# Will this change to a Trainium2 kernel pass its check?

The kernel runs 4 model parts in a row (eva02, gmlpl, whispd, pythia410) on the 8 cores of one Trainium2 chip. It is written with Tile and Bass and kept as a source tree under src/, which a build step joins into one file. The check builds it, runs it in the instruction-level simulator with the race detector on, and compares the outputs with a reference. The source before the change passes.

## The change

~~~diff
--- a/src/common/interleave.py
+++ b/src/common/interleave.py
@@ -60,10 +60,13 @@
             if self.open is None:
                 self.open = left[0]
             self.step()
-    def chain(self, steps):
+    def chain(self, steps, then=None):
         for what in steps:
             if isinstance(what, Wait):
                 self.spend(what)
-            else:
-                self.now += what
+                continue
+            self.now += what
+            if then:
+                then()
+                then = None
 
--- a/src/common/kit.py
+++ b/src/common/kit.py
@@ -13,10 +13,13 @@
     fill: object = None
     ropes: object = None
     mem: object = None
+    gates: dict = field(default_factory=dict)
     vecs: dict = field(default_factory=dict)
     @property
     def nc(self):
         return self.tc.nc
+    def gate(self, stage, ins):
+        self.gates.setdefault(stage, ins)
     def buf(self, name):
         return self.arena.get(name)
 
--- a/src/common/matmul.py
+++ b/src/common/matmul.py
@@ -1,8 +1,10 @@
 from src.common.dims import ACT, ALU
 def chain(kit, out, pairs, tile_position=None, start=True, stop=True):
-    pairs = list(pairs)
+    pairs, first = list(pairs), None
     for i, (lhsT, rhs) in enumerate(pairs):
-        kit.nc.tensor.matmul(out, lhsT, rhs, start=start and i == 0, stop=stop and i == len(pairs) - 1, tile_position=tile_position)
+        ins = kit.nc.tensor.matmul(out, lhsT, rhs, start=start and i == 0, stop=stop and i == len(pairs) - 1, tile_position=tile_position)
+        first = first or ins
+    return first
 def copy_out(kit, engine, out, ps):
     if engine == "act":
         kit.nc.scalar.copy(out, ps)
--- a/src/common/reduce.py
+++ b/src/common/reduce.py
@@ -4,6 +4,5 @@
 def add_up(kit, ps, every, turn, biases, ones):
     nc = kit.nc
     terms = [(turn, every[:, r, :]) for r in range(CORES)] + [(ones, b) for b in biases]
-    for i, (lhsT, rhs) in enumerate(terms):
-        nc.tensor.matmul(ps, lhsT, rhs, start=i == 0, stop=i == len(terms) - 1)
+    return [nc.tensor.matmul(ps, lhsT, rhs, start=i == 0, stop=i == len(terms) - 1) for i, (lhsT, rhs) in enumerate(terms)][0]
 
--- a/src/common/tokens.py
+++ b/src/common/tokens.py
@@ -6,15 +6,9 @@
     def one(i, at):
         lhsT, rhs, first, last = terms[i]
         base = LOW * (i % 2)
-        nc.tensor.matmul(ps[base : base + own, at], lhsT, rhs[:, at], start=first, stop=last, tile_position=(0, base), skip_group_check=True)
-    if halves_last:
-        for at in cols:
-            for i in range(len(terms)):
-                one(i, at)
-    else:
-        for i in range(len(terms)):
-            for at in cols:
-                one(i, at)
+        return nc.tensor.matmul(ps[base : base + own, at], lhsT, rhs[:, at], start=first, stop=last, tile_position=(0, base), skip_group_check=True)
+    order = [(i, at) for at in cols for i in range(len(terms))] if halves_last else [(i, at) for i in range(len(terms)) for at in cols]
+    return [one(i, at) for i, at in order][0]
 def added(kit, out, x, ps, own, tmp, cols):
     for at in cols:
         kit.nc.vector.tensor_tensor(out=tmp[:own, at], in0=x[:, at], in1=ps[:own, at], op=ALU.add)
--- a/src/eva02/down.py
+++ b/src/eva02/down.py
@@ -14,7 +14,8 @@
         raw, hg = kit.buf(f"eva02.hidall.{x}#{t}"), kit.buf(f"eva02.hg.{x}#{t}")
         nc.vector.tensor_tensor(out=hg[:], in0=raw[:, :, :own], in1=gains[:, :, t].unsqueeze(2).to_broadcast([HP, CORES, own]), op=ALU.mult)
         for r in range(CORES):
-            nc.tensor.matmul(gram[:], raw[:, r, :own], raw[:, r, :], start=t == 0 and r == 0, stop=t == HT - 1 and r == CORES - 1)
+            ins = nc.tensor.matmul(gram[:], raw[:, r, :own], raw[:, r, :], start=t == 0 and r == 0, stop=t == HT - 1 and r == CORES - 1)
+            kit.gate(f"e.down.{x}", ins)
         yield Work(0.5)
         if t == HT - 1:
             mv = statistics(kit, gram, own)
--- a/src/eva02/mix.py
+++ b/src/eva02/mix.py
@@ -9,7 +9,8 @@
     mixall, wo, x1, n2, h2T = kit.buf(f"eva02.mixall.{x}"), kit.buf("eva02.wo"), *(kit.buf(f"eva02.{n}.{x}") for n in ("xb", "n2", "h2T"))
     yield Wait(3.0)
     ps = kit.arena.bank(bank, [128, D], FP32, "wo")
-    tokens.products(kit, ps, own, HALVES, ((mixall[:, r, :], wo[:, r, :], r < 2, r >= CORES - 2) for r in range(CORES)), halves_last=True)
+    first = tokens.products(kit, ps, own, HALVES, ((mixall[:, r, :], wo[:, r, :], r < 2, r >= CORES - 2) for r in range(CORES)), halves_last=True)
+    kit.gate(f"e.mix.{x}", first)
     yield Work(2.2)
     tokens.added(kit, x1[:], x1[:], ps, own, x1, HALVES)
     mv = norm.row_stats(kit, x1[:], own, D, EPS)
--- a/src/eva02/mlp.py
+++ b/src/eva02/mlp.py
@@ -14,7 +14,8 @@
         for half in range(2):
             for i, ps in enumerate((gate, up)):
                 out = ps[:].rearrange("p (r j) -> p r j", j=own)
-                chain(kit, out, ((w[i][:, 4 * half + c, cols], h2[half][:, :, c, :]) for c in range(CH // 2)), start=half == 0, stop=half == 1)
+                first = chain(kit, out, ((w[i][:, 4 * half + c, cols], h2[half][:, :, c, :]) for c in range(CH // 2)), start=half == 0, stop=half == 1)
+                kit.gate(f"e.mlp.{x}", first)
                 yield Work(4 * n / 1950)
         sg = sgs.take()
         nc.scalar.activation(sg[:], gate[:], ACT.Silu, bias=kit.vecs["eva02.b_gate"][:, t : t + 1])
--- a/src/gmlpl/gate.py
+++ b/src/gmlpl/gate.py
@@ -26,7 +26,8 @@
         out = ps[m][:, t0 - part.t0 :] if i >= part.source and part.t0 else ps[m][:]
         cols = slice(t0 if i >= part.source and part.t0 else part.t0, part.t0 + n)
         lhsT = kit.buf(f"gmlpl.vn.{i}")[:rows, 128 * m : 128 * m + 128]
-        nc.tensor.matmul(out, lhsT, wT[:rows, i, cols], start=i == 0, stop=True, skip_group_check=True)
+        ins = nc.tensor.matmul(out, lhsT, wT[:rows, i, cols], start=i == 0, stop=True, skip_group_check=True)
+        kit.gate(f"g.gate.{x}", ins)
     def gate(m):
         at = slice(part.t0, part.t0 + n)
         nc.vector.scalar_tensor_tensor(out=side[:], in0=ps[m][:], scalar=kit.vecs["gmlpl.g_s"][:, m : m + 1], in1=term[:, m, at], op0=ALU.mult, op1=ALU.add)
--- a/src/gmlpl/inproj.py
+++ b/src/gmlpl/inproj.py
@@ -22,7 +22,8 @@
     yield Wait(4.0)
     for i, (s0, rows) in enumerate(sources):
         ps, at = banks.take([rows, CHANNELS], FP32, "v"), s0 - part.t0
-        chain(kit, ps[:], [(ROWS.ones(kit, rows), kit.vecs["gmlpl.b_v"])] + [(flat[:, c, at : at + rows], wv[:, c, :]) for c in range(CH)])
+        first = chain(kit, ps[:], [(ROWS.ones(kit, rows), kit.vecs["gmlpl.b_v"])] + [(flat[:, c, at : at + rows], wv[:, c, :]) for c in range(CH)])
+        kit.gate(f"g.in.{x}", first)
         nc.scalar.activation(vg[:rows, i, :], ps[:], ACT.Gelu_apprx_tanh)
         nc.vector.bn_stats(out=stats[:rows, i, :], in_=vg[:rows, i, :])
         yield Work(1.4)
--- a/src/gmlpl/out.py
+++ b/src/gmlpl/out.py
@@ -27,7 +27,8 @@
     total = kit.buf(f"gmlpl.sum.{o}")
     ps = kit.arena.bank(bank, [out.rows, SLICE], FP32, "gsum")
     ident, ones = kit.consts.ident[: out.rows, : out.rows], ROWS.ones(kit, out.rows)
-    reduce.add_up(kit, ps[:], kit.buf(f"gmlpl.partall.{o}"), ident, [kit.vecs["gmlpl.b_out"]], ones)
+    first = reduce.add_up(kit, ps[:], kit.buf(f"gmlpl.partall.{o}"), ident, [kit.vecs["gmlpl.b_out"]], ones)
+    kit.gate(f"g.out.{o}", first)
     copy_out(kit, "act", total[:], ps[:])
     yield Work(0.7)
 
--- a/src/schedule.py
+++ b/src/schedule.py
@@ -93,53 +93,54 @@
     kit.stream.pump("eva02.wup")
     vectors(kit)
     BLOCKS.turn(kit, 7)
-    kit.stream.pump("eva02.wdown#5")
     rest = {"r.attend": e_attend.run(kit, pr), "r.mix": e_mix.run(kit, pr, 4, 6, 2)}
     rest |= {"r.mlp": e_mlp.run(kit, pr, Banks(kit.arena, 4, 4), 6.0), "r.down": e_down.run(kit, pr, 4, 6, 4.0)}
     fill.add("rest", *(marked(*item) for item in rest.items()))
     fill.chain(e_attend.run(kit, pb))
     enter(kit, "e.mix")
     fill.chain(e_mix.run(kit, pb, 0, 2, 2))
+    kit.stream.pump("eva02.wdown#1", kit.gates["e.mix.b"])
     enter(kit, "e.mlp")
-    kit.stream.pump("gmlpl.wpos")
+    fill.chain(e_mlp.run(kit, pb, Banks(kit.arena, 0, 4), 4.0), lambda: kit.stream.pump("gmlpl.wpos", kit.gates["e.mlp.b"]))
     g_prep.lower(kit)
     fill.add("terms", e_terms.run(kit, 6, 7))
-    fill.chain(e_mlp.run(kit, pb, Banks(kit.arena, 0, 4), 4.0))
     fill.add("spatial", g_prep.turn(kit, Banks(kit.arena, 6, 2)), g_prep.terms(kit, Banks(kit.arena, 6, 2)))
     fill.finish("terms")
     enter(kit, "e.down")
-    fill.chain(e_down.run(kit, pb, 0, 2, 3.0))
+    fill.chain(e_down.run(kit, pb, 0, 2, 1.0))
+    w_prep.send_memory(kit)
     kit.wires.gather(y0[:, 0:64, :], kit.buf("eva02.y.b")[:], "R p f -> S R p f")
     fill.add("mask", w_prep.causal(kit, 6))
     fill.finish("spatial")
     fill.reach("r.attend")
     enter(kit, "g.in")
     g_plan.COLS.widen(kit)
-    kit.stream.pump("gmlpl.wu")
+    kit.stream.pump("gmlpl.wu", kit.gates["e.down.b"])
     fill.chain(g_inproj.gather(kit, Banks(kit.arena, 2, 2)))
     fill.chain(g_inproj.side_half(kit, gb, Banks(kit.arena, 0, 2), g_config.SOURCES[:2]))
     fill.chain(g_inproj.gate_half(kit, gb, Banks(kit.arena, 2, 2)))
     fill.reach("r.mix")
     enter(kit, "g.gate")
-    kit.stream.pump("whispd.wcv")
+    kit.stream.pump("whispd.wcv", kit.gates["g.in.b"])
     fill.chain(g_gate.run(kit, gb, 0, 0.5, True))
     fill.reach("r.mlp")
     enter(kit, "g.out")
     g_prep.picks(kit)
     w_plan.COLS.widen(kit)
-    kit.stream.pump("whispd.wcq")
+    kit.stream.pump("whispd.wcq", kit.gates["g.gate.b"])
     fill.chain(g_out.run(kit, g_config.ODD, 0, 3.5))
     kit.wires.gather(kit.buf("whispd.x")[:].rearrange("p (r f) -> p r f", f=g_config.SLICE), kit.buf("gmlpl.sum.odd")[:], "R p f -> S p R f")
     fill.finish("rest")
     enter(kit, "w.self")
     w_prep.compact(kit)
     fill.add("source", w_prep.source(kit, 6))
-    kit.stream.pump("whispd.wdown")
+    kit.stream.pump("whispd.wo2", kit.gates["g.out.odd"])
     kit.consts.turned_rows(kit)
     fill.finish("mask")
     kit.wires.gather(y0[:, 64:80, :], kit.buf("eva02.y.r")[:], "R p f -> S R p f")
     fill.chain(w_self.run(kit))
     fill.finish("source")
+    kit.stream.pump("whispd.wdown", kit.gates["w.heads.q"])
     fill.add("gmlp", g_inproj.side_half(kit, gc, Banks(kit.arena, 6, 2), g_config.SOURCES[2:]), g_inproj.gate_half(kit, gc, Banks(kit.arena, 6, 2)), g_gate.run(kit, gc, 6, 3.0, False), *(g_out.run(kit, o, 6, 4.0) for o in g_config.OTHERS))
     results.split_rows(kit, kit.outs[0], y0, [(row, 0, 8, j0, n) for part, base in ((pb, 0), (pr, 64)) for row, n, j in part.pieces for j0 in [base + j]])
     enter(kit, "w.cross")
--- a/src/whispd/common.py
+++ b/src/whispd/common.py
@@ -21,7 +21,8 @@
         for i in range(2):
             at = slot(kit, i)
             lhsT, rhs = (w[:, c, at], hT[:, c, :]) if c < CH else (bias[:, at], HEAD_ROWS.ones(kit, N))
-            nc.tensor.matmul(ps[HD * i : HD * i + HD, :], lhsT, rhs, start=c == 0, stop=c == CH, skip_group_check=True)
+            ins = nc.tensor.matmul(ps[HD * i : HD * i + HD, :], lhsT, rhs, start=c == 0, stop=c == CH, skip_group_check=True)
+            kit.gate("w.heads." + name, ins)
     copy_out(kit, engine, out[:], ps[:])
 def divided(kit, mixT, out, sums):
     inv = kit.buf("whispd.inv")
@@ -35,6 +36,7 @@
     for j in range(CORES // 2):
         for lhsT, rhs in ((every[:, 2 * j, :], w[:, j, :]), (every[:HD, 2 * j + 1, :], w2[:, j, :])):
             for at in COLS:
-                nc.tensor.matmul(ps[:, at], lhsT, rhs[:, at], start=False, stop=j == CORES // 2 - 1 and lhsT.shape[0] == HD)
+                ins = nc.tensor.matmul(ps[:, at], lhsT, rhs[:, at], start=False, stop=j == CORES // 2 - 1 and lhsT.shape[0] == HD)
+                kit.gate(f"w.proj.{bias.offset}", ins)
     nc.vector.tensor_tensor(out=out, in0=x, in1=ps[:, :D], op=ALU.add)
 
--- a/src/whispd/plan.py
+++ b/src/whispd/plan.py
@@ -21,7 +21,7 @@
     heads = [("w" + n, (P, CH, TRIO), BF16, "g.in" if n in ("ck", "cv") else "g.out", "w.self" if n in ("ck", "cv") else "w.self" if n in "qkv" else "w.cross") for n in ("q", "k", "v", "cq", "ck", "cv")]
     one = heads + [
         ("mem", (96, 2, D), BF16, "boot", "e.attend"),
-        ("memT", (P, CH, PART), BF16, "boot", "e.mix"),
+        ("memT", (P, CH, PART), BF16, "boot", "e.down"),
         ("wcv2", (P, CH, P), BF16, "w.self", "w.self"),
         ("bcv2", (1, P), BF16, "w.self", "w.self"),
         ("ckT", (P, MEM), BF16, "w.self", "w.cross"),
--- a/src/whispd/prep.py
+++ b/src/whispd/prep.py
@@ -14,7 +14,8 @@
             kit.nc.tensor.transpose(ps[:, c, :], mem[:, half, c::CH], kit.consts.ident[:96, :96])
         copy_out(kit, "act" if half else "dve", memT[:, :, 96 * half : 96 * half + 96], ps[:])
         yield Work(0.9)
-    kit.wires.gather(kit.mem[:, :, :, :], memT[:], "R p c m -> S R p c m")
+def send_memory(kit):
+    kit.wires.gather(kit.mem[:, :, :, :], kit.buf("whispd.memT")[:], "R p c m -> S R p c m")
 def compact(kit):
     for i in range(2):
         at, to = common.slot(kit, i), slice(HD * i, HD * i + HD)
~~~

## Review

The diff gives stream.pump a second argument and moves the pumped names, for example eva02.wdown#5 to eva02.wdown#1 in src/schedule.py. Where is pump defined, and which lines across src/ call it or name the stream?

~~~text
$ grep -rnE 'pump\(|Stream|stream\b|\.gate\(|gates' src
src/gmlpl/load.py:3:def stream(kit):
src/gmlpl/load.py:5:        kit.stream.add("gmlpl." + name, lambda: [(kit.buf("gmlpl." + name)[:], src)])
src/schedule.py:7:from src.common.stream import Stream
src/schedule.py:50:        kit.stream = Stream(kit)
src/schedule.py:69:    kit.stream.now(kit.nc.sync, ["vec.rows"], BLOCKS.moves(kit))
src/schedule.py:71:    for load in (e_load.stream, g_load.stream, w_load.stream, p_load.stream):
src/schedule.py:74:    sp, load = kit.nc.sync, kit.stream.now
src/schedule.py:93:    kit.stream.pump("eva02.wup")
src/schedule.py:96:    kit.stream.pump("eva02.wdown#5")
src/schedule.py:104:    kit.stream.pump("gmlpl.wpos")
src/schedule.py:118:    kit.stream.pump("gmlpl.wu")
src/schedule.py:124:    kit.stream.pump("whispd.wcv")
src/schedule.py:130:    kit.stream.pump("whispd.wcq")
src/schedule.py:137:    kit.stream.pump("whispd.wdown")
src/schedule.py:162:    kit.stream.pump("pythia410.wdown")
src/common/kit.py:12:    stream: object = None
src/common/stream.py:3:class Stream:
src/common/stream.py:17:    def pump(self, last, gate=None):
src/common/consts.py:40:            kit.stream.now(dma, ["c." + name], [(flat, src[:, :])])
src/whispd/load.py:4:    kit.stream.now(kit.nc.sync, ["whispd.mem"], [(tile[:], kit.ins["whispd_mem"].rearrange("(t p) d -> p t d", p=96))])
src/whispd/load.py:5:def stream(kit):
src/whispd/load.py:7:        kit.stream.add("whispd." + name, lambda: [(kit.buf("whispd." + name)[:], src)])
src/pythia410/load.py:5:def stream(kit):
src/pythia410/load.py:6:    add, ins = kit.stream.add, kit.ins
src/eva02/load.py:5:    sp, act, ins, load = kit.nc.sync, kit.nc.scalar, kit.ins, kit.stream.now
src/eva02/load.py:17:    sp, ins, load = kit.nc.sync, kit.ins, kit.stream.now
src/eva02/load.py:23:def stream(kit):
src/eva02/load.py:25:        kit.stream.add(name, lambda: [(kit.buf(name)[:], src)])
~~~

The grep put the definition at src/common/stream.py:17 with an existing gate=None parameter, and listed the eight pump calls in src/schedule.py. What does pump do with gate, on which queue do the loads go, and what happens when the name is not found?

~~~text
$ cat -n src/common/stream.py | sed -n '1,50p'
1	from concourse import mybir
2	TURNS = 20
3	class Stream:
4	    def __init__(self, kit):
5	        self.kit, self.loads, self.count = kit, [], 0
6	        self.sems = [kit.tc.alloc_semaphore(f"load{i}") for i in range(TURNS)]
7	    def now(self, engine, names, moves):
8	        kit, sem = self.kit, self.sems[self.count % TURNS]
9	        self.count += 1
10	        tiles, moves = [kit.buf(n) for n in names], list(moves)
11	        with kit.tc.tile_critical(name=f"load_{self.count}", done={(sem, 16 * len(moves)): tiles}):
12	            with kit.nc.allow_non_contiguous_dma(reason="a few values a partition"):
13	                for dst, src in moves:
14	                    engine.dma_start(out=dst, in_=src).then_inc(sem, 16)
15	    def add(self, name, moves):
16	        self.loads.append((name, moves))
17	    def pump(self, last, gate=None):
18	        assert any(name == last for name, _ in self.loads), last
19	        if gate is not None:
20	            nop, dep = self.kit.nc.sync.nop(), mybir.DependencyInfo(mybir.DependencyClass.Sync, mybir.DependencyReason.DATA)
21	            self.kit.tc.add_manual_dep(nop.ins, gate.ins.name, dep, reason="weights beside compute")
22	        while self.loads:
23	            name, moves = self.loads.pop(0)
24	            self.now(self.kit.nc.sync, [name], moves())
25	            if name == last:
26	                return
~~~

Lines 2-26 of src/common/stream.py answer: pump asserts that the name is still listed, puts a nop on nc.sync that depends on the gate if one is given, then issues loads in list order, with semaphores reused every 20 loads. In src/schedule.py, whose hunks move pumps, what phases surround the first pumps?

~~~text
$ cat -n src/schedule.py | sed -n '28,107p'
28	from src.pythia410 import out as p_out
29	from src.pythia410 import plan as p_plan
30	from src.pythia410 import prep as p_prep
31	from src.pythia410 import qkv as p_qkv
32	from src.vectors import BLOCKS
33	from src.whispd import cross_attn as w_cross
34	from src.whispd import load as w_load
35	from src.whispd import mlp as w_mlp
36	from src.whispd import plan as w_plan
37	from src.whispd import prep as w_prep
38	from src.whispd import self_attn as w_self
39	STAGES = (
40	    "boot", "e.qkv", "e.attend", "e.mix", "e.mlp", "e.down", "g.in", "g.gate", "g.out",
41	    "w.self", "w.cross", "w.mlp", "p.attend", "p.out", "end",
42	)
43	def run(tc, ins, outs):
44	    landing = e_plan.landing() + g_plan.landing() + w_plan.landing() + p_plan.landing()
45	    bufs = consts.plan("boot", "end") + Rows.plan() + BLOCKS.plan() + landing + e_plan.bufs() + g_plan.bufs() + w_plan.bufs() + p_plan.bufs()
46	    with ExitStack() as stack:
47	        plan = stack.enter_context(arena.opened(tc, bufs, STAGES))
48	        small = stack.enter_context(tc.tile_pool(name="small", bufs=6))
49	        kit = Kit(tc, ins, outs, plan, small, pid=tc.nc.partition_id(), fill=Fillers())
50	        kit.stream = Stream(kit)
51	        kit.fill.idle = lambda us: warm.idle(kit, us)
52	        y0 = tc.nc.dram_tensor("y0_all", [CORES, 80, e_config.D], BF16)
53	        y1 = tc.nc.dram_tensor("y1_all", [416, CORES, g_config.SLICE], BF16)
54	        kit.mem = tc.nc.dram_tensor("mem_all", [CORES, 128, 6, 192], BF16)
55	        dsts = [kit.buf(b.name)[:] for b in landing] + [y0[:, :, :], y1[:, :, :], kit.mem[:, :, :, :]]
56	        kit.wires = stack.enter_context(exchange.opened(tc, dsts, 48))
57	        stack.enter_context(tc.manual_schedule())
58	        begin(kit)
59	        layers(kit, y0, y1)
60	def enter(kit, stage):
61	    kit.arena.now = stage
62	def begin(kit):
63	    kit.consts = consts.Consts(kit)
64	    kit.consts.warm(kit)
65	    warm.idle(kit, 5.0)
66	    e_load.first(kit)
67	    w_load.memory(kit)
68	    kit.nc.gpsimd.memset(kit.buf("vec.rows")[:], 0.0)
69	    kit.stream.now(kit.nc.sync, ["vec.rows"], BLOCKS.moves(kit))
70	    e_load.owned(kit)
71	    for load in (e_load.stream, g_load.stream, w_load.stream, p_load.stream):
72	        load(kit)
73	def vectors(kit):
74	    sp, load = kit.nc.sync, kit.stream.now
75	    load(sp, ["rows"], [*e_plan.ROWS.moves(kit), *g_plan.ROWS.moves(kit), *w_plan.HEAD_ROWS.moves(kit), *w_plan.ROWS.moves(kit), *p_plan.ROWS.moves(kit)])
76	    load(sp, ["gmlpl.cols"], g_plan.COLS.moves(kit))
77	    load(sp, ["whispd.cols"], w_plan.COLS.moves(kit))
78	    load(sp, ["pythia410.cols"], p_plan.COLS.moves(kit))
79	    load(sp, ["pythia410.angle"], p_load.angles(kit))
80	def layers(kit, y0, y1):
81	    fill, pb, pr = kit.fill, e_config.PART_B, e_config.PART_R
82	    gb, gc = g_config.PART_B, g_config.PART_C
83	    kit.ropes = Ring(kit.arena, "eva02.rope", 4)
84	    enter(kit, "e.qkv")
85	    fill.chain(e_qkv.run(kit))
86	    e_boot.blanks(kit)
87	    e_plan.COLS.widen(kit)
88	    e_boot.residuals(kit)
89	    fill.add("q", e_qkv.rest_of_q(kit))
90	    fill.add("turn", w_prep.turn_memory(kit, 6))
91	    fill.finish("q", "turn")
92	    enter(kit, "e.attend")
93	    kit.stream.pump("eva02.wup")
94	    vectors(kit)
95	    BLOCKS.turn(kit, 7)
96	    kit.stream.pump("eva02.wdown#5")
97	    rest = {"r.attend": e_attend.run(kit, pr), "r.mix": e_mix.run(kit, pr, 4, 6, 2)}
98	    rest |= {"r.mlp": e_mlp.run(kit, pr, Banks(kit.arena, 4, 4), 6.0), "r.down": e_down.run(kit, pr, 4, 6, 4.0)}
99	    fill.add("rest", *(marked(*item) for item in rest.items()))
100	    fill.chain(e_attend.run(kit, pb))
101	    enter(kit, "e.mix")
102	    fill.chain(e_mix.run(kit, pb, 0, 2, 2))
103	    enter(kit, "e.mlp")
104	    kit.stream.pump("gmlpl.wpos")
105	    g_prep.lower(kit)
106	    fill.add("terms", e_terms.run(kit, 6, 7))
107	    fill.chain(e_mlp.run(kit, pb, Banks(kit.arena, 0, 4), 4.0))
~~~

The grep over src/ placed the stream function of src/eva02 in src/eva02/load.py at line 23. In which order are the eva02 weights listed, and does eva02.wdown#1 exist before #5?

~~~text
$ cat -n src/eva02/load.py | sed -n '1,40p'
1	from concourse import bass
2	from src.eva02.config import CH, D, HP, HT, KT, PARTS
3	from src.eva02.plan import COLS, FIRST
4	def first(kit):
5	    sp, act, ins, load = kit.nc.sync, kit.nc.scalar, kit.ins, kit.stream.now
6	    cs = kit.buf("eva02.cs")
7	    for i in range(KT):
8	        load(sp, [f"eva02.x#{i}"], [(kit.buf(f"eva02.x#{i}")[:], ins["eva02_x"][128 * i : 128 * i + 128, :])])
9	    kit.consts.load(kit, act)
10	    load(act, ["eva02.cs"], [(cs[:, :, 32 * i : 32 * i + 32], ins[f"eva02_{key}"].rearrange("(t p) f -> p t f", p=128)) for i, key in enumerate(("cos", "sin"))])
11	    for key in "kvq":
12	        load(act, ["eva02.w" + key], [(kit.buf("eva02.w" + key)[:], ins[f"eva02_w_{key}"].rearrange("(p c) n -> p c n", c=CH))])
13	    load(sp, ["eva02.first.cols"], FIRST.moves(kit))
14	    row = kit.buf("eva02.bqkv")
15	    load(sp, ["eva02.bqkv"], [(row[:, i, :], ins["eva02_b_" + n].rearrange("(o n) -> o n", o=1)) for i, n in enumerate("qkv")])
16	def owned(kit):
17	    sp, ins, load = kit.nc.sync, kit.ins, kit.stream.now
18	    for part in PARTS:
19	        xo = kit.buf(f"eva02.xo.{part.name}")
20	        load(sp, [f"eva02.xo.{part.name}"], [(xo[row : row + n, :], ins["eva02_x"][bass.ds(kit.pid * n + t0, n), :]) for t0, n, row in part.pieces])
21	    load(sp, ["eva02.bo"], [(kit.buf("eva02.bo")[:], ins["eva02_b_o"].rearrange("(o n) -> o n", o=1).to_broadcast([64, D]))])
22	    load(sp, ["eva02.cols"], COLS.moves(kit))
23	def stream(kit):
24	    def whole(name, src):
25	        kit.stream.add(name, lambda: [(kit.buf(name)[:], src)])
26	    ins = kit.ins
27	    whole("eva02.wo", ins["eva02_w_o"].rearrange("(k p) n -> p k n", p=128))
28	    for key in ("gate", "up"):
29	        whole("eva02.w" + key, ins[f"eva02_w_{key}"].rearrange("(p c) n -> p c n", c=CH))
30	    src = ins["eva02_w_down"].rearrange("(r t p) n -> p t r n", t=HT, p=HP)
31	    for k in range(2 * HT):
32	        whole(f"eva02.wdown#{k}", src[:, k // 2, 4 * (k % 2) : 4 * (k % 2) + 4, :])
~~~

src/eva02/load.py lines 27-32 list wo, wgate, wup and then wdown#0 to wdown#(2*HT-1), so #1 precedes #5 if HT is 3 or more. The diff moves a pump into chain's new then argument; how does src/common/interleave.py order fillers, waits and that callback?

~~~text
$ cat -n src/common/interleave.py | sed -n '1,68p'
1	from dataclasses import dataclass, field
2	class Work(float):
3	    pass
4	class Wait(float):
5	    pass
6	class Mark(str):
7	    pass
8	def marked(name, steps):
9	    yield from steps
10	    yield Mark(name)
11	@dataclass
12	class Filler:
13	    name: str
14	    steps: object
15	    ready: float = 0.0
16	@dataclass
17	class Fillers:
18	    now: float = 0.0
19	    queue: list = field(default_factory=list)
20	    open: object = None
21	    marks: set = field(default_factory=set)
22	    idle: object = None
23	    def add(self, name, *stages):
24	        self.queue.append(Filler(name, (what for steps in stages for what in steps), self.now))
25	    def step(self):
26	        f = self.open
27	        try:
28	            what = next(f.steps)
29	        except StopIteration:
30	            self.queue.remove(f)
31	            self.open = None
32	            return
33	        if isinstance(what, Mark):
34	            self.marks.add(what)
35	        elif isinstance(what, Wait):
36	            f.ready, self.open = self.now + what, None
37	        else:
38	            self.now += what
39	    def reach(self, mark):
40	        while mark not in self.marks:
41	            if self.open is None:
42	                self.open = next((f for f in self.queue if f.ready <= self.now), None)
43	            if self.open is None:
44	                self.now = min(f.ready for f in self.queue)
45	                continue
46	            self.step()
47	    def spend(self, us):
48	        end = self.now + us
49	        while self.now < end:
50	            if self.open is None:
51	                self.open = next((f for f in self.queue if f.ready <= self.now), None)
52	            if self.open is None:
53	                until = min([end, *(f.ready for f in self.queue)])
54	                self.idle(until - self.now)
55	                self.now = until
56	                continue
57	            self.step()
58	    def finish(self, *names):
59	        while left := [f for f in self.queue if f.name in names]:
60	            if self.open is None:
61	                self.open = left[0]
62	            self.step()
63	    def chain(self, steps):
64	        for what in steps:
65	            if isinstance(what, Wait):
66	                self.spend(what)
67	            else:
68	                self.now += what
~~~

The same hunk of src/schedule.py lines 104-107 adds the terms filler only after the MLP chain instead of before it. Which lines of src/eva02/terms.py read or write which tiles and banks, and does the new position change what they read?

~~~text
$ cat -n src/eva02/terms.py | sed -n '1,40p'
1	from concourse import bass
2	from src.common.dims import ALU, FP32, P
3	from src.common.interleave import Wait, Work
4	from src.eva02.config import D, HCH, HT
5	from src.vectors import BLOCKS
6	HALVES = (slice(0, 512), slice(512, D))
7	ROWS = 64
8	def run(kit, bank, spread_bank):
9	    nc = kit.nc
10	    w = [kit.buf(f"eva02.wdown#{i}") for i in range(6)]
11	    own, two, every = (kit.buf("eva02." + n) for n in ("own12", "two12", "all12"))
12	    at = BLOCKS.at["eva02.g_hid"][0]
13	    gb = kit.buf("vec.cols16")[:112, at : at + 2 * HCH]
14	    ps = kit.arena.bank(bank, [2, P], FP32, "s12")
15	    for k in range(HCH):
16	        r, t = k // HT, k % HT
17	        nc.tensor.matmul(ps[:], gb[:, k::HCH], w[2 * t + r // 4][:, r % 4, bass.ds(kit.pid * P, P)], start=k == 0, stop=k == HCH - 1)
18	    nc.vector.tensor_copy(two[:, 0, :], ps[:])
19	    nc.vector.tensor_tensor(out=own[:], in0=ps[:], in1=two[:, 0, :], op=ALU.subtract)
20	    nc.vector.tensor_copy(two[:, 1, :], own[:])
21	    kit.wires.gather(every[:], two[:], "R p i f -> S p i R f")
22	    yield Work(2.0)
23	    yield Wait(4.0)
24	    sums = [every[:, i].rearrange("p r f -> p (r f)") for i in range(2)]
25	    for i, out in enumerate((kit.buf("eva02.s1"), kit.buf("eva02.s2"))):
26	        pick = kit.consts.ident[0:2, i : i + 1].to_broadcast([2, ROWS])
27	        for at in HALVES:
28	            ps = kit.arena.bank(spread_bank, [ROWS, 512], FP32, "spread")
29	            nc.tensor.matmul(ps[:], pick, sums[0][:, at], start=True, stop=False)
30	            nc.tensor.matmul(ps[:], pick, sums[1][:, at], start=False, stop=i == 0)
31	            if i == 1:
32	                nc.tensor.matmul(ps[:], kit.consts.ones[0:1, :ROWS], kit.vecs["eva02.b_down"][0:1, at], start=False, stop=True)
33	            nc.scalar.copy(out[:, at], ps[:])
34	            yield Work(0.7)
~~~

Lines 60-68 of src/common/interleave.py and src/eva02/terms.py lines 10-33 answer: finish opens a filler regardless of ready, and terms reads wdown#0-#5 and gathers two12 into all12. Hazards: (a) memT sharing bytes until e.down; (b) all12 landing late; (c) weights used before their new pump; (d) a missing gate key; (e) the nop blocking nc.sync; (f) gather order; (g) banks 6-7. What lifetimes decide a and b?

~~~text
$ grep -rnE 'memT|12"|12\b.*"e\.|heads\(|"s1"|"s2"|wdown|kit\.mem\b|y0_all|"wo2|wcv2|\("w(u|v|pos|o|o2|cq|cv|up|co|co2)"|def landing|def bufs|def (get|bank|opened|gather|take)' src
src/gmlpl/inproj.py:7:def gather(kit, turn_banks):
src/gmlpl/plan.py:23:def bufs():
src/gmlpl/plan.py:26:        ("wu", (P, CH, CHANNELS), BF16, "g.in", c),
src/gmlpl/plan.py:27:        ("wv", (P, CH, CHANNELS), BF16, "g.in", c),
src/gmlpl/plan.py:31:        ("wpos", (P, 4, N), BF16, "e.mlp", "e.down"),
src/gmlpl/plan.py:51:def landing():
src/gmlpl/load.py:7:    whole("wpos", ins["gmlpl_w_pos0"].rearrange("(t p) s -> p t s", p=128))
src/gmlpl/load.py:9:    for name, at in (("wv", HID), ("wu", 0)):
src/schedule.py:52:        y0 = tc.nc.dram_tensor("y0_all", [CORES, 80, e_config.D], BF16)
src/schedule.py:54:        kit.mem = tc.nc.dram_tensor("mem_all", [CORES, 128, 6, 192], BF16)
src/schedule.py:55:        dsts = [kit.buf(b.name)[:] for b in landing] + [y0[:, :, :], y1[:, :, :], kit.mem[:, :, :, :]]
src/schedule.py:96:    kit.stream.pump("eva02.wdown#5")
src/schedule.py:137:    kit.stream.pump("whispd.wdown")
src/schedule.py:162:    kit.stream.pump("pythia410.wdown")
src/common/arena.py:60:    def get(self, name):
src/common/arena.py:73:    def bank(self, bank, shape, dtype, name):
src/common/arena.py:79:    def take(self, shape, dtype, name):
src/common/arena.py:86:    def take(self):
src/common/arena.py:93:def opened(tc, bufs, stages):
src/common/exchange.py:10:    def gather(self, dst, src, pattern):
src/common/exchange.py:15:def opened(tc, dsts, sends):
src/whispd/mlp.py:11:    wup, wdown = kit.buf("whispd.wup"), kit.buf("whispd.wdown")
src/whispd/mlp.py:20:            nc.tensor.matmul(ps[:, at], hid[:, t, :], wdown[:, t, at], start=t == 0, stop=t == HT - 1)
src/whispd/plan.py:20:def bufs():
src/whispd/plan.py:24:        ("memT", (P, CH, PART), BF16, "boot", "e.mix"),
src/whispd/plan.py:25:        ("wcv2", (P, CH, P), BF16, "w.self", "w.self"),
src/whispd/plan.py:29:        ("wo", (P, 4, D), BF16, "w.self", "w.cross"),
src/whispd/plan.py:30:        ("wo2", (HD, 4, D), BF16, "w.self", "w.cross"),
src/whispd/plan.py:31:        ("wco", (P, 4, D), BF16, "w.self", "w.mlp"),
src/whispd/plan.py:32:        ("wco2", (HD, 4, D), BF16, "w.self", "w.mlp"),
src/whispd/plan.py:33:        ("wup", (P, CH, HID), BF16, "w.self", "w.mlp"),
src/whispd/plan.py:34:        ("wdown", (P, HT, D), BF16, "w.self", "w.mlp"),
src/whispd/plan.py:54:def landing():
src/whispd/load.py:11:    for n in ("wo", "wco"):
src/whispd/load.py:15:    whole("wup", ins["whispd_w_up"].rearrange("(p c) n -> p c n", c=CH))
src/whispd/load.py:16:    whole("wdown", ins["whispd_w_down"].rearrange("(t p) n -> p t n", p=128))
src/whispd/prep.py:9:    mem, memT = kit.buf("whispd.mem"), kit.buf("whispd.memT")
src/whispd/prep.py:12:        ps = banks.take([P, CH, 96], BF16, "memT")
src/whispd/prep.py:15:        copy_out(kit, "act" if half else "dve", memT[:, :, 96 * half : 96 * half + 96], ps[:])
src/whispd/prep.py:17:    kit.wires.gather(kit.mem[:, :, :, :], memT[:], "R p c m -> S R p c m")
(66 lines in all)
~~~

src/whispd/plan.py:24 gave memT's old span of boot to e.mix, src/gmlpl/plan.py:31 put wpos in e.mlp to e.down, and src/whispd/prep.py:17 held the gather; all12's span and the gate names were not in the printed part. The get and bank definitions point to src/common/arena.py: how are addresses chosen, and does get check the stage?

~~~text
$ cat -n src/common/arena.py | sed -n '1,80p'
1	from contextlib import contextmanager
2	from dataclasses import dataclass
3	from concourse import bass
4	from src.common.dims import BANK, bytes_of
5	@dataclass(frozen=True)
6	class Buf:
7	    name: str
8	    shape: tuple
9	    dtype: object
10	    first: str
11	    last: str
12	def place(bufs, stages, limit):
13	    at = {s: i for i, s in enumerate(stages)}
14	    items = []
15	    for b in bufs:
16	        lo, hi = at[b.first], at[b.last]
17	        assert lo <= hi, b
18	        items.append((b.name, bytes_of(b.shape, b.dtype), lo, hi))
19	    assert len({n for n, *_ in items}) == len(items), "two buffers of one name"
20	    keys = (
21	        lambda i: (-i[1] * (1 + i[3] - i[2]), i[0]),
22	        lambda i: (-i[1], i[2], i[0]),
23	        lambda i: (i[2], -i[3], -i[1], i[0]),
24	        lambda i: (-(i[3] - i[2]), -i[1], i[0]),
25	    )
26	    worst = []
27	    for key in keys:
28	        order = sorted(items, key=key)
29	        for _ in range(40):
30	            out, top, late = lowest(order)
31	            if top <= limit:
32	                return out
33	            worst.append((top, late))
34	            order.remove(late)
35	            order.insert(0, late)
36	    raise AssertionError(f"SBUF plan: {min(worst)} for {limit}")
37	def lowest(order):
38	    put, out, top, late = [], {}, 0, None
39	    for item in order:
40	        name, size, lo, hi = item
41	        here = 0
42	        for o, e in sorted((o, o + s) for o, s, l, h in put if l <= hi and lo <= h):
43	            if here + size <= o:
44	                break
45	            here = max(here, e)
46	        put.append((here, size, lo, hi))
47	        out[name] = here
48	        if here + size > top:
49	            top, late = here + size, item
50	    return out, top, late
51	class Arena:
52	    def __init__(self, sbuf, psum, bufs, stages, limit):
53	        self.sbuf, self.psum = sbuf, psum
54	        self.bufs = {b.name: b for b in bufs}
55	        self.offsets = place(bufs, stages, limit)
56	        self.tiles = {}
57	        self.count = 0
58	        self.at = {s: i for i, s in enumerate(stages)}
59	        self.now = stages[0]
60	    def get(self, name):
61	        if name not in self.tiles:
62	            self.tiles[name] = self.fresh(name)
63	        self.check(name)
64	        return self.tiles[name]
65	    def check(self, name):
66	        b = self.bufs[name]
67	        assert self.at[b.first] <= self.at[self.now] <= self.at[b.last], f"{name} lives from {b.first} to {b.last}, not in {self.now}"
68	    def fresh(self, name):
69	        b = self.bufs[name]
70	        self.check(name)
71	        self.count += 1
72	        return self.sbuf.tile(list(b.shape), b.dtype, name=f"{name.replace('.', '_')}_{self.count}", offset=self.offsets[name])
73	    def bank(self, bank, shape, dtype, name):
74	        self.count += 1
75	        return self.psum.tile(list(shape), dtype, name=f"ps_{name}_{self.count}", offset=bank * BANK)
76	class Banks:
77	    def __init__(self, arena, first, turns, width=1):
78	        self.arena, self.first, self.turns, self.width, self.n = arena, first, turns, width, 0
79	    def take(self, shape, dtype, name):
80	        b = self.first + (self.n % self.turns) * self.width
~~~

The earlier grep named src/common/exchange.py:10-15 and src/gmlpl/plan.py:51. What are the planned stage spans in the plan files for eva02, gmlpl and whispd tiles, so that memT's longer span and the landing tiles can be weighed?

~~~text
$ grep -rnE '"(boot|e\.qkv|e\.attend|e\.mix|e\.mlp|e\.down)"' src
src/gmlpl/plan.py:12:    "boot",
src/gmlpl/plan.py:31:        ("wpos", (P, 4, N), BF16, "e.mlp", "e.down"),
src/gmlpl/plan.py:32:        ("wT", (P, len(SOURCES), N), BF16, "e.down", c),
src/gmlpl/plan.py:33:        ("rs", (33, 2, N), BF16, "e.down", "e.down"),
src/gmlpl/plan.py:34:        ("rsf", (33, N), FP32, "e.down", "e.down"),
src/gmlpl/plan.py:35:        ("term", (P, M, N), FP32, "e.down", c),
src/gmlpl/plan.py:56:            Buf(f"gmlpl.hall.{x}", (P, CH, CORES, own), BF16, "boot", last),
src/gmlpl/plan.py:57:            Buf(f"gmlpl.statall.{x}", (P, CORES, part.tiles * 6), FP32, "boot", last),
src/gmlpl/plan.py:59:    return out + [Buf(f"gmlpl.partall.{o.name}", (o.rows, CORES, SLICE), BF16, "boot", LAST["c"]) for o in (ODD, *OTHERS)]
src/schedule.py:40:    "boot", "e.qkv", "e.attend", "e.mix", "e.mlp", "e.down", "g.in", "g.gate", "g.out",
src/schedule.py:45:    bufs = consts.plan("boot", "end") + Rows.plan() + BLOCKS.plan() + landing + e_plan.bufs() + g_plan.bufs() + w_plan.bufs() + p_plan.bufs()
src/schedule.py:84:    enter(kit, "e.qkv")
src/schedule.py:92:    enter(kit, "e.attend")
src/schedule.py:101:    enter(kit, "e.mix")
src/schedule.py:103:    enter(kit, "e.mlp")
src/schedule.py:110:    enter(kit, "e.down")
src/common/consts.py:9:        Buf("c.widen", (64, 2, P), BF16, first, "e.qkv"),
src/common/consts.py:13:        Buf("junk", (P, 1024), BF16, first, "e.qkv"),
src/common/vectors.py:37:        return [Buf("rows", (97, cls.WIDTH), BF16, "boot", "p.out")]
src/common/vectors.py:55:            Buf("vec.rows", (self.n, 128), BF16, "boot", "e.attend"),
src/common/vectors.py:56:            Buf("vec.cols16", (128, self.n), BF16, "e.attend", "g.out"),
src/common/vectors.py:57:            Buf("vec.cols", (128, self.n), FP32, "e.attend", "p.out"),
src/whispd/plan.py:9:    "boot",
src/whispd/plan.py:23:        ("mem", (96, 2, D), BF16, "boot", "e.attend"),
src/whispd/plan.py:24:        ("memT", (P, CH, PART), BF16, "boot", "e.mix"),
src/whispd/plan.py:56:        Buf("whispd.x", (N, D), BF16, "boot", "w.mlp"),
src/whispd/plan.py:57:        Buf("whispd.mixall", (P, CORES, N), BF16, "boot", "w.cross"),
src/whispd/plan.py:58:        Buf("whispd.cmixall", (P, CORES, N), BF16, "boot", "w.mlp"),
src/whispd/plan.py:59:        Buf("whispd.partall", (N, CORES, SLICE), BF16, "boot", "w.mlp"),
src/whispd/plan.py:60:        Buf("whispd.y", (N, 1024), BF16, "boot", "p.out"),
src/pythia410/plan.py:8:    "boot",
src/pythia410/plan.py:27:        ("angle", (B, 2, ROT), BF16, "boot", "p.attend"),
src/pythia410/plan.py:47:        Buf("pythia410.partall", (B, CORES, SLICE), BF16, "boot", "p.out"),
src/pythia410/plan.py:48:        Buf("pythia410.yall", (B, CORES, SLICE), BF16, "boot", "end"),
src/eva02/plan.py:6:FIRST = Columns("eva02.first", [(n, f"eva02_{n}", 128, CH, by_partition(CH)) for n in ("g_a", "b_a")], "boot", "e.qkv")
src/eva02/plan.py:7:COLS = Columns("eva02", [(n, f"eva02_{n}", 128, CH, by_partition(CH)) for n in ("g_m", "b_m")], "boot", "g.out")
src/eva02/plan.py:12:        ("cs", (P, KT, 64), BF16, "boot", "e.qkv"),
src/eva02/plan.py:13:        ("csT", (64, N), BF16, "boot", "e.qkv"),
src/eva02/plan.py:14:        *((f"w{n}", (P, CH, P), BF16, "boot", "e.qkv") for n in "qkv"),
src/eva02/plan.py:15:        ("wf", (P, CH, 3, P), BF16, "boot", "e.qkv"),
(73 lines in all)
~~~

src/common/arena.py:12-50 and 65-67 answer: place packs spans from boot to end with first-fit under a limit and asserts otherwise, and get asserts the stage. memT's span to e.down covers send_memory's get. The grep named src/common/exchange.py:10 for the gather that send_memory now issues later; how are gathers ordered, counted and tied to readers of kit.mem and all12?

~~~text
$ cat -n src/common/exchange.py | sed -n '1,50p'
1	from contextlib import contextmanager
2	from src.common.dims import GROUP
3	class Wires:
4	    def __init__(self, cc):
5	        self.cc, self.left = cc, list(cc.sems)
6	    def _send(self, dst, src, **how):
7	        sem = self.left.pop(0)
8	        inc = self.cc.remote_dma_broadcast_einops(dst, src, remote_sem=sem, **how)
9	        self.cc.wait_inc(sem, inc, acquire=[dst])
10	    def gather(self, dst, src, pattern):
11	        self._send(dst, src, repeat=pattern)
12	    def scatter(self, dst, src, pattern, **sizes):
13	        self._send(dst, src, rearrange=pattern, sizes=sizes or None)
14	@contextmanager
15	def opened(tc, dsts, sends):
16	    with tc.collective(replica_groups=GROUP, shared_outs=dsts, sems=sends) as cc:
17	        yield Wires(cc)
~~~

The last grep named src/eva02/plan.py:6-15 but was cut before the tiles of terms and wdown. What spans do wdown, own12, two12, all12, s1 and s2 have, and which eva02 tiles are live in e.mlp and e.down, where memT now takes extra bytes?

~~~text
$ cat -n src/eva02/plan.py | sed -n '1,75p'
1	from src.common.arena import Buf, ring_bufs
2	from src.common.dims import BF16, CORES, FP32, P
3	from src.common.vectors import Columns, Rows, as_row, by_partition, plain
4	from src.eva02.config import CH, D, HCH, HP, HT, KT, N, PARTS
5	LAST = {"b": "g.in", "r": "w.self"}
6	FIRST = Columns("eva02.first", [(n, f"eva02_{n}", 128, CH, by_partition(CH)) for n in ("g_a", "b_a")], "boot", "e.qkv")
7	COLS = Columns("eva02", [(n, f"eva02_{n}", 128, CH, by_partition(CH)) for n in ("g_m", "b_m")], "boot", "g.out")
8	ROWS = Rows("eva02", 0, [("b_down", "eva02_b_down", D, as_row)])
9	BLOCKS = [(f"eva02.{n}", f"eva02_{n}", HT, HP, plain) for n in ("b_gate", "b_up")] + [(f"eva02.{n}", f"eva02_{n}", HCH, HP, plain) for n in ("g_hid", "b_hid")]
10	def bufs():
11	    one = [
12	        ("cs", (P, KT, 64), BF16, "boot", "e.qkv"),
13	        ("csT", (64, N), BF16, "boot", "e.qkv"),
14	        *((f"w{n}", (P, CH, P), BF16, "boot", "e.qkv") for n in "qkv"),
15	        ("wf", (P, CH, 3, P), BF16, "boot", "e.qkv"),
16	        ("hT", (P, CH, N), BF16, "e.qkv", "e.qkv"),
17	        ("cosT", (P, N), BF16, "boot", "e.qkv"),
18	        ("sinT", (P, N), BF16, "boot", "e.qkv"),
19	        ("bqkv", (1, 3, P), BF16, "boot", "e.qkv"),
20	        ("biases", (1, 3, P), BF16, "boot", "e.qkv"),
21	        ("qT", (P, N), BF16, "e.qkv", "e.down"),
22	        ("kT", (P, N), BF16, "e.qkv", "e.down"),
23	        ("v", (P, KT, P), BF16, "e.qkv", "e.down"),
24	        ("wo", (P, CORES, D), BF16, "e.attend", "g.in"),
25	        ("bo", (64, D), BF16, "boot", "e.qkv"),
26	        *((f"w{n}", (P, CH, HT * HP), BF16, "e.attend", "g.gate") for n in ("gate", "up")),
27	        *((f"wdown#{k}", (HP, 4, D), BF16, "e.attend", "g.out") for k in range(2 * HT)),
28	        ("own12", (2, P), FP32, "e.mix", "e.mlp"),
29	        ("two12", (2, 2, P), BF16, "e.mix", "e.mlp"),
30	        ("s1", (64, D), FP32, "e.mix", "g.out"),
31	        ("s2", (64, D), FP32, "e.mix", "g.out"),
32	    ]
33	    out = [Buf("eva02." + n, *rest) for n, *rest in one]
34	    out += [Buf(f"eva02.x#{i}", (P, D), BF16, "boot", "e.qkv") for i in range(KT)]
35	    out += ring_bufs("eva02.n", 2, (P, D), BF16, "e.qkv", "e.qkv")
36	    out += ring_bufs("eva02.rope", 4, (P, 320), BF16, "e.qkv", "e.qkv")
37	    for part in PARTS:
38	        x, own, n, last = part.name, part.own, part.n, LAST[part.name]
39	        attend = ("e.attend", "e.attend" if x == "b" else "e.down")
40	        mine = [
41	            ("xo", (own, D), BF16, "boot", "e.qkv"),
42	            ("xb", (own, D), FP32, "boot", last),
43	            ("mixT", (P, n), BF16, "e.attend", "e.mix" if x == "b" else "g.in"),
44	            ("n2", (own, D), BF16, "e.mix", last),
45	            ("h2T", (P, CH, own), BF16, "e.mix", last),
46	            ("y", (own, D), BF16, "e.down", "w.mlp"),
47	        ]
48	        out += [Buf(f"eva02.{a}.{x}", *rest) for a, *rest in mine]
49	        out += ring_bufs(f"eva02.p.{x}", 3, (P, N), BF16, *attend)
50	        out += ring_bufs(f"eva02.pT.{x}", 3, (P, KT, P), BF16, *attend)
51	        out += ring_bufs(f"eva02.sg.{x}", 2, (HP, n), BF16, "e.mlp", last)
52	        out += ring_bufs(f"eva02.hid.{x}", HT, (HP, n), BF16, "e.mlp", last)
53	        out += ring_bufs(f"eva02.hg.{x}", HT, (HP, CORES, own), BF16, "e.down", last)
54	    return out + FIRST.plan() + COLS.plan()
55	def landing():
56	    out = [Buf("eva02.all12", (2, 2, CORES, P), BF16, "boot", "e.down")]
57	    for part in PARTS:
58	        x, own, last = part.name, part.own, LAST[part.name]
59	        out += [Buf(f"eva02.mixall.{x}", (P, CORES, own), BF16, "boot", "e.mix" if x == "b" else "g.in")]
60	        out += [Buf(f"eva02.h2all{i}.{x}", (P, CORES, CH // 2, own), BF16, "boot", last) for i in range(2)]
61	        out += [Buf(f"eva02.hidall.{x}#{t}", (HP, CORES, own + 1), BF16, "boot", last) for t in range(HT)]
62	    return out
~~~

src/common/exchange.py:7-9 gives each gather its own semaphore and acquires dst, closing (f); src/eva02/plan.py:27 and 56 hold wdown from e.attend to g.out and all12 from boot to e.down, closing (b) and helping (c). Lifetime (a) remains: which dimensions and which limit for place decide whether memT still fits in e.mlp and e.down?

~~~text
$ grep -rnE '^(N|M|D|CH|KT|HT|HP|HCH|SLICE|CHANNELS|PART|PARTS|PART_[A-Z]|SOURCES|ODD|OTHERS|CORES|LIMIT|P|[A-Z]+, .*) =|limit|Buf\("c\.|WIDTH =|Arena\(|SBUF' src
src/gmlpl/config.py:2:N, D, HID = 512, 768, 3072
src/gmlpl/config.py:4:CH = 6
src/gmlpl/config.py:5:M = 3
src/gmlpl/config.py:6:CHANNELS = 128 * M
src/gmlpl/config.py:7:SLICE = D // 8
src/gmlpl/config.py:9:SOURCES = ((0, 96), (96, 96), (192, 128), (320, 128), (448, 64))
src/gmlpl/config.py:21:PART_B = Part("b", 24, 0, 0, 2, 0)
src/gmlpl/config.py:22:PART_C = Part("c", 40, 192, 2, 3, 24)
src/gmlpl/config.py:23:PARTS = (PART_B, PART_C)
src/gmlpl/config.py:31:ODD = Out("odd", PART_B, 1, 96, 2)
src/gmlpl/config.py:32:OTHERS = (Out("even", PART_B, 0, 96, 2), Out("c0", PART_C, 0, 128, 1), Out("c1", PART_C, 128, 128, 1), Out("c2", PART_C, 256, 64, 1))
src/common/arena.py:12:def place(bufs, stages, limit):
src/common/arena.py:31:            if top <= limit:
src/common/arena.py:36:    raise AssertionError(f"SBUF plan: {min(worst)} for {limit}")
src/common/arena.py:52:    def __init__(self, sbuf, psum, bufs, stages, limit):
src/common/arena.py:55:        self.offsets = place(bufs, stages, limit)
src/common/arena.py:94:    limit = 204 * 1024
src/common/arena.py:96:        yield Arena(sbuf, psum, bufs, stages, limit)
src/common/dims.py:8:CORES = 8
src/common/dims.py:9:P = 128
src/common/consts.py:7:        Buf("c.ident", (P, P), BF16, first, last),
src/common/consts.py:8:        Buf("c.turn", (P, P), BF16, first, last),
src/common/consts.py:9:        Buf("c.widen", (64, 2, P), BF16, first, "e.qkv"),
src/common/consts.py:10:        Buf("c.ones", (P, P), BF16, first, last),
src/common/consts.py:11:        Buf("c.minus", (P, P), BF16, first, last),
src/common/consts.py:12:        Buf("c.turn48", (96, 96), BF16, first, last),
src/common/consts.py:14:        Buf("c.wide", (P, 512), BF16, first, last),
src/common/consts.py:15:        Buf("c.half", (P, 8), FP32, first, last),
src/common/vectors.py:27:    WIDTH = 2816
src/whispd/config.py:1:N, D, HEADS, HD = 96, 768, 12, 64
src/whispd/config.py:4:CH = 6
src/whispd/config.py:5:PART = MEM // 8
src/whispd/config.py:6:KT = MEM // 128
src/whispd/config.py:9:HT = 3
src/whispd/config.py:10:SLICE = D // 8
src/pythia410/config.py:1:B, D, HD = 48, 1024, 64
src/pythia410/config.py:4:CH = 8
src/pythia410/config.py:6:HID, HT = 512, 4
src/pythia410/config.py:7:SLICE = D // 8
src/eva02/config.py:2:N, D, HEADS, HD = 640, 1024, 16, 64
(47 lines in all)
~~~

The last grep gave limit = 204 * 1024 and the main dimensions, not every buffer, so (a) stays open. Known eva02 weights in e.down are wo 16384, wgate and wup 2 * 5376 if HT * HP is 336, and wdown 6 * 8192 bytes. (f) is closed for kit.mem's own semaphore; (d), (g) and the library side of (e) stay open. Does the changed kernel pass?

## Verdict

1. The change delays weight loads behind matmul gates, moves the wpos pump into chain, adds terms after it, and sends memT in e.down.
2. Weights: terms reads wdown#0-#5 (terms.py:10-17). Before, pump(wdown#5) preceded it. Now stream.py:22-26 pops in list order (load.py:31-32), so wdown#1 then wpos loads #2-#5, and terms is added after the chain. Generators are lazy, and wdown lives e.attend to g.out (eva02/plan.py:27). Closed for terms; r.down reaching wdown early is unlikely, not excluded.
3. The nop on nc.sync (stream.py:20-21) waits for a gate recorded earlier, so a cycle is unlikely. The library side was not read: open, low weight.
4. Gathers: exchange.py:7-9 takes a fresh semaphore for each and acquires dst; all12 lives boot to e.down (plan.py:56). Closed for the delayed terms gather.
5. Gate keys and PSUM banks 6-7: arena.py:73-75 places banks by number; finish opens terms when no filler is open (interleave.py:58-62). src/schedule.py:97-98 passes banks 4 and 6 to r.mix and r.down, and Banks(kit.arena, 4, 4) to r.mlp; callers' names and r.attend's banks were not read: open, low weight.
6. Weightiest: memT, CH * PART * 2 = 6 * 192 * 2 = 2304 bytes, stays through e.down. place honours spans (arena.py:42), so no live tile shares its bytes; get's stage check holds. The limit is 204 * 1024 bytes; the whole e.down sum was not completed. It likely fits, but stays open.

Forecast: passes.

## The check

~~~text
tile_stack_eva02_gmlpl_whispd_pythia410.py: 51 modules, 1964 lines
Relative error of output 0 in the simulator: 4.868e-03
Relative error of output 1 in the simulator: 6.221e-03
Relative error of output 2 in the simulator: 7.748e-03
Relative error of output 3 in the simulator: 8.255e-03
1 passed
~~~

## What the pass rests on

The check passed with output errors up to 8.255e-03, and src/ now holds the changed kernel. Safety likely rests on the order in src/schedule.py: the callback loads wdown#2-#5, then terms reads them. Which printed lines now stand around that chain, so that terms could be run before the loads?

~~~text
$ cat -n src/schedule.py | sed -n '96,124p'
96	    rest = {"r.attend": e_attend.run(kit, pr), "r.mix": e_mix.run(kit, pr, 4, 6, 2)}
97	    rest |= {"r.mlp": e_mlp.run(kit, pr, Banks(kit.arena, 4, 4), 6.0), "r.down": e_down.run(kit, pr, 4, 6, 4.0)}
98	    fill.add("rest", *(marked(*item) for item in rest.items()))
99	    fill.chain(e_attend.run(kit, pb))
100	    enter(kit, "e.mix")
101	    fill.chain(e_mix.run(kit, pb, 0, 2, 2))
102	    kit.stream.pump("eva02.wdown#1", kit.gates["e.mix.b"])
103	    enter(kit, "e.mlp")
104	    fill.chain(e_mlp.run(kit, pb, Banks(kit.arena, 0, 4), 4.0), lambda: kit.stream.pump("gmlpl.wpos", kit.gates["e.mlp.b"]))
105	    g_prep.lower(kit)
106	    fill.add("terms", e_terms.run(kit, 6, 7))
107	    fill.add("spatial", g_prep.turn(kit, Banks(kit.arena, 6, 2)), g_prep.terms(kit, Banks(kit.arena, 6, 2)))
108	    fill.finish("terms")
109	    enter(kit, "e.down")
110	    fill.chain(e_down.run(kit, pb, 0, 2, 1.0))
111	    w_prep.send_memory(kit)
112	    kit.wires.gather(y0[:, 0:64, :], kit.buf("eva02.y.b")[:], "R p f -> S R p f")
113	    fill.add("mask", w_prep.causal(kit, 6))
114	    fill.finish("spatial")
115	    fill.reach("r.attend")
116	    enter(kit, "g.in")
117	    g_plan.COLS.widen(kit)
118	    kit.stream.pump("gmlpl.wu", kit.gates["e.down.b"])
119	    fill.chain(g_inproj.gather(kit, Banks(kit.arena, 2, 2)))
120	    fill.chain(g_inproj.side_half(kit, gb, Banks(kit.arena, 0, 2), g_config.SOURCES[:2]))
121	    fill.chain(g_inproj.gate_half(kit, gb, Banks(kit.arena, 2, 2)))
122	    fill.reach("r.mix")
123	    enter(kit, "g.gate")
124	    kit.stream.pump("whispd.wcv", kit.gates["g.in.b"])
~~~

src/eva02/terms.py lines 10-17 read wdown#0-#5, and src/common/arena.py:60-64 makes a tile on its first get, even if that get is a reader. What do the libraries say of a read whose bytes were not written through that tensor, and does the message come at the build or the run?

~~~text
$ grep -rnE 'uninitialized|potentially conflicting|never written|before (it is|being) written|unwritten' lib/concourse
(library or docs, not printed)
~~~

The start of the MLP decides when the callback runs. In src/eva02/mlp.py, shown in the diff, which steps come before the first Work, and so before the loads of wdown#2 to wpos?

~~~text
$ cat -n src/eva02/mlp.py | sed -n '1,35p'
1	from src.common.arena import Banks, Ring
2	from src.common.dims import ACT, ALU, FP32
3	from src.common.interleave import Wait, Work
4	from src.common.matmul import chain
5	from src.eva02.config import CH, HP, HT
6	def run(kit, part, banks, wait):
7	    nc, x, own, n = kit.nc, part.name, part.own, part.n
8	    h2, w = [kit.buf(f"eva02.h2all{i}.{x}") for i in range(2)], [kit.buf("eva02.w" + a) for a in ("gate", "up")]
9	    sgs = Ring(kit.arena, f"eva02.sg.{x}", 2)
10	    yield Wait(wait)
11	    for t in range(HT):
12	        hid, cols = kit.buf(f"eva02.hid.{x}#{t}"), slice(HP * t, HP * t + HP)
13	        gate, up = (banks.take([HP, n], FP32, name) for name in ("gate", "up"))
14	        for half in range(2):
15	            for i, ps in enumerate((gate, up)):
16	                out = ps[:].rearrange("p (r j) -> p r j", j=own)
17	                first = chain(kit, out, ((w[i][:, 4 * half + c, cols], h2[half][:, :, c, :]) for c in range(CH // 2)), start=half == 0, stop=half == 1)
18	                kit.gate(f"e.mlp.{x}", first)
19	                yield Work(4 * n / 1950)
20	        sg = sgs.take()
21	        nc.scalar.activation(sg[:], gate[:], ACT.Silu, bias=kit.vecs["eva02.b_gate"][:, t : t + 1])
22	        nc.vector.scalar_tensor_tensor(out=hid[:], in0=up[:], scalar=kit.vecs["eva02.b_up"][:, t : t + 1], in1=sg[:], op0=ALU.add, op1=ALU.mult)
23	        kit.wires.scatter(kit.buf(f"eva02.hidall.{x}#{t}")[:, :, :own], hid[:], "R p (S j) -> S p R j", j=own)
~~~

src/eva02/mlp.py:10-19 shows a Wait, then matmuls, the gate and the first Work, so the callback has its key; the lib/ grep pointed to lib/concourse/bass_interp_rust.pyi:462, where a comment on the interpreter's check_uninitialized_reads says that by default a read of bytes that nobody wrote, or that a different tensor wrote last, raises, and that it may be switched off where values are not being tested. Does the kernel fail if terms runs whole before src/schedule.py:104 issues the loads of wdown#2-#5?

The change leaves wdown#2-#5 unloaded until the callback at src/schedule.py:104, so its safety rests on terms being added after that chain. src/eva02/terms.py:15-17 reads wdown#2 at k = 1, since r = 0 and t = 1 if HT is 3. With terms added and finished before the chain, that matmul has no earlier load to wait for; the load comes later and can at most wait for the reader. The read should find bytes that were not written through that tile, and the simulator's read check should stop the run.

~~~diff
--- a/src/schedule.py
+++ b/src/schedule.py
@@ -101,9 +101,10 @@
     fill.chain(e_mix.run(kit, pb, 0, 2, 2))
     kit.stream.pump("eva02.wdown#1", kit.gates["e.mix.b"])
     enter(kit, "e.mlp")
+    fill.add("terms", e_terms.run(kit, 6, 7))
+    fill.finish("terms")
     fill.chain(e_mlp.run(kit, pb, Banks(kit.arena, 0, 4), 4.0), lambda: kit.stream.pump("gmlpl.wpos", kit.gates["e.mlp.b"]))
     g_prep.lower(kit)
-    fill.add("terms", e_terms.run(kit, 6, 7))
     fill.add("spatial", g_prep.turn(kit, Banks(kit.arena, 6, 2)), g_prep.terms(kit, Banks(kit.arena, 6, 2)))
     fill.finish("terms")
     enter(kit, "e.down")
~~~

Bad read: the simulator should stop in the s12 matmul of src/eva02/terms.py:17, reading an eva02.wdown tile, likely #2, whose bytes are uninitialized or last written through another tensor.

~~~text
tile_stack_eva02_gmlpl_whispd_pythia410.py: 51 modules, 1965 lines
E   concourse.bass_interp.WorkerFailure: Worker process crashed during simulation: 1 (exit code 1), 2 (exit code 1), 3 (exit code 1), 4 (exit code 1), 5 (exit code 1), 6 (exit code 1), 7 (exit code 1), 8 (exit code 1)
E   Worker 1 raised RuntimeError: Attempt to read data for sbuf tensor eva02_wdown#2_183_1042 (id: 164) accessed memory that's potentially conflicting with
E     - eva02_x#4_43_191 (debug: Some(OpDebugInfo(OpDebugInfoData { op_name: None, tensorizer_id: None, filename: Some("tile_stack_eva02_gmlpl_whispd_pythia410.py"), lineno: Some(93), bass_funcname: Some("common_arena__Arena.fresh"), kernel_name: Some("test_tile_stack_eva02_gmlpl_whispd_pythia410:timed_kernel"), 
E    [len(self.mem_ids) = 320]
E   caused by RuntimeError: in instruction I-1050: OpDebugInfo(OpDebugInfoData { op_name: None, tensorizer_id: None, filename: Some("tile_stack_eva02_gmlpl_whispd_pythia410.py"), lineno: Some(1164), bass_funcname: Some("eva02_terms__run"), kernel_name: Some("test_tile_stack_eva02_gmlpl_whispd_pythia410:timed_kernel"), 
E   (The other workers' errors are in this exception's `raised`, and on stderr.)
1 failed
~~~

## Why

In src/schedule.py the changed kernel pumps as far as eva02.wdown#1 at line 102; the callback given to fill.chain at line 104 pumps on to gmlpl.wpos. Since src/eva02/load.py:31-32 lists wdown in rising order, that callback issues the loads of wdown#2-#5. Terms, which reads wdown#0-#5 (src/eva02/terms.py:10-17), is added at line 106, after the chain, and the check passed. With terms added and finished before the chain, and nothing else changed, the run failed: worker 1 raised in eva02_terms__run on a read of eva02_wdown#2, potentially conflicting with eva02_x#4. The runs do not isolate the nops on nc.sync, the later send_memory or memT's longer span. In these runs, terms emitted after the loads of all the wdown tiles it reads passed, and terms emitted ahead of the loads of some of them failed.

Read before the verdict: src/common/stream.py:1-50, src/schedule.py:28-107, src/eva02/load.py:1-40, src/common/interleave.py:1-68, src/eva02/terms.py:1-40, src/common/arena.py:1-80, src/common/exchange.py:1-50, src/eva02/plan.py:1-75.
